# Will this change to a Trainium2 kernel pass its check?

The kernel runs 3 model parts in a row (bertb, ebf, cerebras) on the 8 cores of one Trainium2 chip. It is written with Tile and Bass and kept as a source tree under src/, which a build step joins into one file. The check builds it, runs it in the instruction-level simulator with the race detector on, and compares the outputs with a reference. The source before the change passes.

## The change

~~~diff
--- a/src/common/sems.py
+++ b/src/common/sems.py
@@ -14,7 +14,7 @@
     granted: object
     done: tuple
 ATT = ("sc", "mx", "nm", "rw", "rc", "st", "ex", "av", "mv")
-RX = ("mix0a", "mix0b", "mix0c", "key0", "key1", "val0", "val1", "hand", "seg2", "mix2a", "mix2b", "row2a", "row2b", "sum2a", "sum2b", "out0", "out1", "out2a", "out2b", "kv_free", "hand_free", "cer_free")
+RX = ("mix0a", "mix0b", "mix0c", "key", "val", "hand", "seg2", "mix2a", "mix2b", "row2a", "row2b", "sum2a", "sum2b", "out0", "out1", "out2a", "out2b", "kv_free", "hand_free", "cer_free")
 FIRST = ("pid", "wk", "wq", "wv", "x0", "x1", "x2", "x3", "x4", "vec", "row", "rows0", "xpad", "own", "bcast", "bcast0", "pbpad", "row1", "row2", "vec2", "xs2", "ebf_bias0", "ebf_bias1")
 def alloc(tc):
     new = tc.alloc_semaphore
--- a/src/ebf/attend.py
+++ b/src/ebf/attend.py
@@ -14,8 +14,8 @@
         k, y, t = self.k, self.y, self.k.t
         if pair:
             y.wait(k.nc.tensor, self.done["biased", 2 * pair - 1])
-        if pair in (0, 3):
-            k.nc.tensor.wait_ge(k.s.rx[f"key{pair // 3}"], 16)
+        if pair == 0:
+            k.nc.tensor.wait_ge(k.s.rx["key"], 16)
         for g in range(3):
             for h in (2 * pair, 2 * pair + 1):
                 rows = slice(64 * (h % 2), 64 * (h % 2) + 64)
@@ -58,8 +58,8 @@
         self.done["copy", h] = y.up("act", engine.copy(dst, self.turned(h))) if h % 2 else y.up("dve", engine.tensor_copy(dst, self.turned(h)))
     def product(self, h):
         k, y, t = self.k, self.y, self.k.t
-        if h in (0, 6):
-            k.nc.tensor.wait_ge(k.s.rx[f"val{h // 6}"], 16)
+        if h == 0:
+            k.nc.tensor.wait_ge(k.s.rx["val"], 16)
         y.wait(k.nc.tensor, self.done["copy", h], *([self.done["bank7"]] if h == 8 else []))
         pairs = [(t["probT"][:, h % 2, g, :], t["value_all"][:, 2 * (g % 3) + g // 3, HEAD * h : HEAD * h + HEAD]) for g in range(6)]
         self.done["product", h] = y.up("pe", accumulate(k.nc, k.arena.bank(6, 128, HEAD, HEAD * h), pairs))
--- a/src/ebf/gate.py
+++ b/src/ebf/gate.py
@@ -61,13 +61,17 @@
 def gains(k, y, scaled):
     nc, t = k.nc, k.t
     gain, bias = cols(t["vec"], column("ebf_g_s"), 12), cols(t["vec"], column("ebf_b_s"), 12)
-    y.wait(nc.vector, scaled)
-    y.wait(nc.scalar, scaled)
-    for c in range(7):
-        y.up("dve", nc.vector.tensor_scalar(t["uT"][:, c, :], t["cT"][:, c, :], gain[c], bias[c], ALU.mult, ALU.add))
-    for c in range(7, 12):
-        y.up("act", nc.scalar.activation(out=t["uT"][:, c, :], in_=t["cT"][:, c, :], func=ACT.Identity, bias=bias[c], scale=gain[c]))
-    return y.at("dve"), y.at("act")
+    for engine in (nc.vector, nc.gpsimd, nc.scalar):
+        y.wait(engine, scaled)
+    for c in range(12):
+        out, src = t["uT"][:, c, :], t["cT"][:, c, :]
+        if c < 7:
+            y.up("dve", nc.vector.tensor_scalar(out, src, gain[c], bias[c], ALU.mult, ALU.add))
+        elif c < 10:
+            y.up("pool", nc.gpsimd.tensor_scalar(out, src, gain[c], bias[c], ALU.mult, ALU.add))
+        else:
+            y.up("act", nc.scalar.activation(out=out, in_=src, func=ACT.Identity, bias=bias[c], scale=gain[c]))
+    return y.at("dve"), y.at("pool"), y.at("act")
 def edges(k, y, gained):
     t = k.t
     y.wait(k.nc.vector, *gained)
--- a/src/ebf/hand.py
+++ b/src/ebf/hand.py
@@ -4,7 +4,7 @@
 def norm_rows(k, n):
     nc, s, t = k.nc, k.s, k.t
     m, x = 32, t["y1"][0:32, :]
-    nc.gpsimd.wait_ge(s.tx, 112)
+    nc.gpsimd.wait_ge(s.tx, 80)
     nc.gpsimd.wait_ge(s.dve, n.dve)
     nc.gpsimd.wait_ge(s.act, n.act)
     exchange.gather(k, k.dram["y1_all"][:, :], x, "seg2", "R p f -> S (R p) f")
--- a/src/ebf/norm_in.py
+++ b/src/ebf/norm_in.py
@@ -2,20 +2,25 @@
 from src.common.mm import cols, halves
 from src.common.vec import column
 from src.ebf.config import EPS, LOC
-def emit(k, n):
+def emit(k, y):
     nc, s, t = k.nc, k.s, k.t
     x = t["y0b"][:]
-    nc.vector.wait_ge(s.dve, n.dve)
-    norm.stats(nc, s, n.dve, halves(x), t["stat"], LOC, 16, EPS, t["par"])
-    norm.apply(nc, s, n.dve + 4, n.pool + 1, t["xhat"][:], x, t["stat"], LOC, 16)
-    nc.tensor.wait_ge(s.dve, n.dve + 5)
+    y.wait(nc.vector, y.at("dve"))
+    norm.stats(nc, s, y.n.dve, halves(x), t["stat"], LOC, 16, EPS, t["par"])
+    norm.apply(nc, s, y.n.dve + 4, y.n.pool + 1, t["xhat"][:], x, t["stat"], LOC, 16)
+    y.add(dve=5, pool=1)
+    y.wait(nc.tensor, y.at("dve"))
     transpose.to_psum(nc, s, k.arena, t["xhat"], t["ident"], LOC, (0, 1))
-    nc.vector.wait_ge(s.pe, n.pe + 1)
-    nc.scalar.wait_ge(s.pe, n.pe + 2)
+    y.add(pe=2)
+    nc.vector.wait_ge(s.pe, y.n.pe - 1)
+    nc.scalar.wait_ge(s.pe, y.n.pe)
+    marks = []
     for out, g, b in (("haT", "ebf_g_a", "ebf_b_a"), ("hgT", "ebf_g_g", "ebf_b_g")):
         outs = [t[out][:, c, :] for c in range(6)]
         gain, bias = cols(t["vec"], column(g), 6), cols(t["vec"], column(b), 6)
         transpose.out_dve(nc, s, k.arena, outs, gain, bias, LOC, 0)
         transpose.out_act(nc, s, k.arena, outs, gain, bias, LOC, 1)
-    return n._replace(dve=n.dve + 11, pool=n.pool + 1, act=n.act + 6, pe=n.pe + 2)
+        y.add(dve=3, act=3)
+        marks.append((y.at("dve"), y.at("act")))
+    return marks
 
--- a/src/ebf/project.py
+++ b/src/ebf/project.py
@@ -2,70 +2,49 @@
 from src.common.mm import accumulate, cols, pair
 from src.common.types import ACT, ALU
 from src.common.vec import column
-from src.ebf.config import D, LOC, OWN, own
+from src.ebf.config import LOC, OWN, own
 from src.ebf.plan import B_V
-KEY_DONE = (2, 1, 3, 2, 5, 3)
-KEY_PE = (1, 2, 3, 5, 6, 7)
-VALUE_PE = (4, 8)
-def keys_values(k, n):
+def keys_values(k, y, turned):
     nc, s, t = k.nc, k.s, k.t
-    out, src = t["ha_own"][:, :, 0:OWN].rearrange("p c (g q) -> p c g q", g=3), t["haT"][:].rearrange("p c (g q) -> p c g q", g=3)
-    nc.vector.wait_ge(s.dve, n.dve - 3)
-    nc.vector.wait_ge(s.act, n.act - 3)
-    nc.vector.tensor_copy(out, src[:, :, :, 4:36]).then_inc(s.dve, 1)
     stream.arrived(nc.tensor, s, k.u["ebf_k"])
-    nc.tensor.wait_ge(s.dve, n.dve - 3)
-    nc.tensor.wait_ge(s.act, n.act - 3)
-    for half in range(2):
-        for m in range(3 * half, 3 * half + 3):
-            key(k, n, m)
-        value(k, n, half)
-    return n._replace(pe=n.pe + 8, dve=n.dve + 5, act=n.act + 4)
-def key(k, n, m):
-    nc, s, t = k.nc, k.s, k.t
+    y.wait(nc.tensor, *turned)
+    keys = []
+    for m in range(6):
+        keys.append(key(k, y, m, keys[m - 2] if m >= 2 else None))
+        if m == 0:
+            out, src = t["ha_own"][:, :, 0:OWN].rearrange("p c (g q) -> p c g q", g=3), t["haT"][:].rearrange("p c (g q) -> p c g q", g=3)
+            y.wait(nc.vector, *turned)
+            y.wait(nc.tensor, y.up("dve", nc.vector.tensor_copy(out, src[:, :, :, 4:36])))
+    stream.arrived(nc.tensor, s, k.u["ebf_v"])
+    nc.tensor.wait_ge(s.first["row1"], 48)
+    y.wait(nc.tensor, y.at("pool"))
+    return keys[4:], [value(k, y, b) for b in range(2)]
+def key(k, y, m, free):
+    nc, t = k.nc, k.t
     bias = cols(t["vec"], column("ebf_b_k"), 6)[m]
-    engine, count = (s.act, n.act) if m % 2 else (s.dve, n.dve)
-    ps, w = k.arena.bank(2 + m % 2, 128, OWN), k.u["ebf_k"].tensor
-    free = (engine, count + KEY_DONE[m - 2]) if m >= 2 else None
-    accumulate(nc, ps, [(w[:, c, 128 * m : 128 * m + 128], own(t["haT"][:, c, :])) for c in range(6)], after=free).then_inc(s.pe, 1)
-    dst = t["key_own"][:, m, :]
+    ps, w, dst = k.arena.bank(2 + m % 2, 128, OWN), k.u["ebf_k"].tensor, t["key_own"][:, m, :]
+    there = y.up("pe", accumulate(nc, ps, [(w[:, c, 128 * m : 128 * m + 128], own(t["haT"][:, c, :])) for c in range(6)], after=free))
+    y.wait(nc.scalar if m % 2 else nc.vector, there)
     if m % 2:
-        nc.scalar.wait_ge(s.pe, n.pe + KEY_PE[m])
-        nc.scalar.activation(out=dst, in_=ps, func=ACT.Identity, bias=bias).then_inc(s.act, 1)
-    else:
-        nc.vector.wait_ge(s.pe, n.pe + KEY_PE[m])
-        nc.vector.tensor_scalar(dst, ps, bias, None, ALU.add).then_inc(s.dve, 1)
-def value(k, n, b):
-    nc, s, t = k.nc, k.s, k.t
-    w = k.u["ebf_v"]
-    if b == 0:
-        stream.arrived(nc.tensor, s, w)
-        nc.tensor.wait_ge(s.first["row1"], 48)
-        nc.tensor.wait_ge(s.dve, n.dve + 1)
-        nc.tensor.wait_ge(s.pool, n.pool)
+        return y.up("act", nc.scalar.activation(out=dst, in_=ps, func=ACT.Identity, bias=bias))
+    return y.up("dve", nc.vector.tensor_scalar(dst, ps, bias, None, ALU.add))
+def value(k, y, b):
+    nc, t = k.nc, k.t
     ps, part = pair(k.arena, 6, 128)[:, b], slice(384 * b, 384 * b + 384)
     accumulate(nc, ps, [(t["ones"][:, 0:128], t["rows1"][:, B_V + 384 * b : B_V + 384 * b + 384])], stop=False)
-    accumulate(nc, ps, [(t["ha_own"][:, c, :], w.tensor[:, c, part]) for c in range(6)], start=False).then_inc(s.pe, 1)
+    there = y.up("pe", accumulate(nc, ps, [(t["ha_own"][:, c, :], k.u["ebf_v"].tensor[:, c, part]) for c in range(6)], start=False))
     dst, src = t["value_own"][:, part], pair(k.arena, 6, OWN)[:, b]
-    if b:
-        nc.scalar.wait_ge(s.pe, n.pe + VALUE_PE[b])
-        nc.scalar.copy(dst, src).then_inc(s.act, 1)
-    else:
-        nc.vector.wait_ge(s.pe, n.pe + VALUE_PE[b])
-        nc.vector.tensor_copy(dst, src).then_inc(s.dve, 1)
-def send(k, n):
-    nc, s, t = k.nc, k.s, k.t
-    nc.gpsimd.wait_ge(s.tx, 48)
+    y.wait(nc.scalar if b else nc.vector, there)
+    return y.up("act", nc.scalar.copy(dst, src)) if b else y.up("dve", nc.vector.tensor_copy(dst, src))
+def send(k, y, keys, values):
+    nc, t = k.nc, k.t
+    nc.gpsimd.wait_ge(k.s.tx, 48)
     exchange.granted(k, "kv_free")
-    for i in range(2):
-        nc.gpsimd.wait_ge(s.dve, n.dve - 2 + 2 * i)
-        nc.gpsimd.wait_ge(s.act, n.act - 3 + 2 * i)
-        part = slice(3 * i, 3 * i + 3)
-        to, mine = t["key_all"][:, :, part].rearrange("p r m q -> p r (m q)"), t["key_own"][:, part].rearrange("p m q -> p (m q)")
-        exchange.gather(k, to, mine, f"key{i}", "R p f -> S p R f")
-        nc.gpsimd.wait_ge(s.act if i else s.dve, n.act if i else n.dve - 1)
-        part = slice(384 * i, 384 * i + 384)
-        exchange.gather(k, t["value_all"][:, :, part], t["value_own"][:, part], f"val{i}", "R (g i) f -> S (R i) g f", g=6)
+    y.wait(nc.gpsimd, *keys)
+    to, mine = t["key_all"][:].rearrange("p r m q -> p r (m q)"), t["key_own"][:].rearrange("p m q -> p (m q)")
+    exchange.gather(k, to, mine, "key", "R p f -> S p R f")
+    y.wait(nc.gpsimd, *values)
+    exchange.gather(k, t["value_all"][:], t["value_own"][:], "val", "R (g i) f -> S (R i) g f", g=6)
 def queries(k, n):
     nc, s, t = k.nc, k.s, k.t
     w = k.u["ebf_q"]
--- a/src/schedule.py
+++ b/src/schedule.py
@@ -77,7 +77,7 @@
     nc.sync.wait_ge(s.tx, 48)
     upto = [u.name for u in units].index("ebf_out0") + 1
     stream.load(nc, s, units[2:upto])
-    nc.sync.wait_ge(s.rx["val1"], 16)
+    nc.sync.wait_ge(s.tx, 80)
     stream.load(nc, s, units[upto:])
     flow.run(x1_pads)
     n = norms.norm_m1(k, y.n, bertb_plan.AFTER["down", 1, 23])
@@ -99,17 +99,19 @@
     k.nc.sync.wait_ge(k.s.rx["mix0a"], 16)
     step(10, 11)
 def ebf(k, n, pid):
-    n = norm_in.emit(k, n)
-    n = ebf_project.keys_values(k, n)
-    keys = n.dve
-    ebf_project.send(k, n)
+    y = Tally(k, n)
+    h_a, h_g = norm_in.emit(k, y)
+    keys, values = ebf_project.keys_values(k, y, h_a)
+    ready = y.n.dve
+    ebf_project.send(k, y, keys, values)
+    n = y.n
     n = norms.norm_m0(k, n, bertb_plan.PE_END)
     normed = n.dve
     y = Tally(k, n)
     taps.merge(k, y, 0, 4)
     n = taps.prob_rows(k, y.n)
     rows = k.s.pool, n.pool
-    y = Tally(k, gate.up(k, n, keys, normed))
+    y = Tally(k, gate.up(k, n, ready, normed))
     scaled = gate.scale(k, y)
     y.n = ebf_project.queries(k, y.n)
     queries = y.at("act")
~~~

## Review

The diff merges four key and value gathers into two and changes waits on s.tx, the semaphore of sends. This first look, taken from the hunks at src/schedule.py, asks which steps stand around the changed sync wait and around ebf.

~~~text
$ cat -n src/schedule.py | sed -n '50,129p'
50	    consts.load_id(k.nc, k.s, k.t)
51	    load.first(k)
52	def bertb(k, pid):
53	    nc, s, t = k.nc, k.s, k.t
54	    n = consts.emit(nc, s, Counts(), k.arena, t)
55	    k.regs["half"] = consts.parity(k, n)
56	    early_loads(k, pid)
57	    n = project.frames(k, n)
58	    n = project.emit(k, n)
59	    n = project.half_of_b(k, n)
60	    nc.gpsimd.remote_dma_hostgen_rebase()
61	    y = Tally(k, n)
62	    queries = y.at("pool")
63	    ffn.pads(k, y)
64	    flow = ffn.Flow(k, y, y.at("pool"))
65	    mix.send_segs(k, y)
66	    mix.send_a(k)
67	    attend_order.emit(k, y, queries, flow.beside())
68	    tables.load(k, tables.GELU)
69	    flow.turn(1)
70	    mix.send_b(k)
71	    exchange.grant(k, "kv_free", pe=bertb_plan.AFTER["turn", 1, 0])
72	    x1_pads, rows1 = ffn.late_pads(k, y)
73	    load.late_sync(k)
74	    units = [u for u in k.u.values() if 0 < u.after <= ebf_plan.PE_PROJECT]
75	    stream.load(nc, s, units[:2])
76	    ebf_load.rows(k, rows1[1])
77	    nc.sync.wait_ge(s.tx, 48)
78	    upto = [u.name for u in units].index("ebf_out0") + 1
79	    stream.load(nc, s, units[2:upto])
80	    nc.sync.wait_ge(s.rx["val1"], 16)
81	    stream.load(nc, s, units[upto:])
82	    flow.run(x1_pads)
83	    n = norms.norm_m1(k, y.n, bertb_plan.AFTER["down", 1, 23])
84	    return taps.select(k, n)
85	def early_loads(k, pid):
86	    early = [u for u in k.u.values() if not u.after]
87	    step = lambda lo, hi: stream.load(k.nc, k.s, early[lo:hi])
88	    step(0, 4)
89	    load.rows_sync(k)
90	    load.own_sync(k, pid)
91	    step(4, 6)
92	    vec.load(k.nc, k.s, k.ins, k.t["vec_rows"], 0, 12)
93	    step(6, 8)
94	    vec.load(k.nc, k.s, k.ins, k.t["vec_rows"], 12, None)
95	    cer_load.columns(k, pid)
96	    load.own_last(k, pid)
97	    step(8, 10)
98	    ebf_load.position_bias(k)
99	    k.nc.sync.wait_ge(k.s.rx["mix0a"], 16)
100	    step(10, 11)
101	def ebf(k, n, pid):
102	    n = norm_in.emit(k, n)
103	    n = ebf_project.keys_values(k, n)
104	    keys = n.dve
105	    ebf_project.send(k, n)
106	    n = norms.norm_m0(k, n, bertb_plan.PE_END)
107	    normed = n.dve
108	    y = Tally(k, n)
109	    taps.merge(k, y, 0, 4)
110	    n = taps.prob_rows(k, y.n)
111	    rows = k.s.pool, n.pool
112	    y = Tally(k, gate.up(k, n, keys, normed))
113	    scaled = gate.scale(k, y)
114	    y.n = ebf_project.queries(k, y.n)
115	    queries = y.at("act")
116	    gained = gate.gains(k, y, scaled)
117	    attention = ebf_attend.Attention(k, y, rows)
118	    attention.begin(queries, scaled)
119	    taps.late_pads(k, y, gained)
120	    attention.run(gate.edges(k, y, gained))
121	    exchange.grant(k, "hand_free", dve=y.n.dve)
122	    output.send(k, y.n)
123	    y.n = cer_load.zero(k, y.n)
124	    cer_load.rows(k, y.n, pid)
125	    stream.load(k.nc, k.s, [u for u in k.u.values() if u.after > ebf_plan.PE_PROJECT])
126	    merge.project(k, y)
127	    n = merge.emit(k, y.n)
128	    n = fold.bias_column(k, n)
129	    column = n.dve
~~~

The look answered who stands around: units from upto on are loaded by sync after val1, in the new code after s.tx 80; the units with after above PE_PROJECT are loaded inside ebf, at line 125. From the s.tx waits in the diff, this grep asks for each s.tx wait, each gather, grant and rx name over src.

~~~text
$ grep -rnE '\btx\b|gather\(|\.grant\(|granted\(|rx\[|key[01]|val[01]|send_segs|remote_dma|RX\b' src
src/ebf/hand.py:7:    nc.gpsimd.wait_ge(s.tx, 112)
src/ebf/hand.py:10:    exchange.gather(k, k.dram["y1_all"][:, :], x, "seg2", "R p f -> S (R p) f")
src/ebf/hand.py:26:    exchange.granted(k, "hand_free")
src/ebf/hand.py:29:    exchange.gather(k, to, mine, "hand", "R p f -> S p R f")
src/ebf/project.py:58:    nc.gpsimd.wait_ge(s.tx, 48)
src/ebf/project.py:59:    exchange.granted(k, "kv_free")
src/ebf/project.py:65:        exchange.gather(k, to, mine, f"key{i}", "R p f -> S p R f")
src/ebf/project.py:68:        exchange.gather(k, t["value_all"][:, :, part], t["value_own"][:, part], f"val{i}", "R (g i) f -> S (R i) g f", g=6)
src/ebf/attend.py:18:            k.nc.tensor.wait_ge(k.s.rx[f"key{pair // 3}"], 16)
src/ebf/attend.py:62:            k.nc.tensor.wait_ge(k.s.rx[f"val{h // 6}"], 16)
src/schedule.py:60:    nc.gpsimd.remote_dma_hostgen_rebase()
src/schedule.py:65:    mix.send_segs(k, y)
src/schedule.py:71:    exchange.grant(k, "kv_free", pe=bertb_plan.AFTER["turn", 1, 0])
src/schedule.py:77:    nc.sync.wait_ge(s.tx, 48)
src/schedule.py:80:    nc.sync.wait_ge(s.rx["val1"], 16)
src/schedule.py:99:    k.nc.sync.wait_ge(k.s.rx["mix0a"], 16)
src/schedule.py:121:    exchange.grant(k, "hand_free", dve=y.n.dve)
src/schedule.py:143:    exchange.grant(k, "cer_free", dve=n.dve)
src/common/exchange.py:5:    k.nc.gpsimd.remote_dma_broadcast_einops(out, in_, remote_sem=k.s.rx[sem], local_sem=k.s.tx, rearrange=pattern)
src/common/exchange.py:6:def gather(k, out, in_, sem, pattern, **sizes):
src/common/exchange.py:7:    k.nc.gpsimd.remote_dma_broadcast_einops(out, in_, remote_sem=k.s.rx[sem], local_sem=k.s.tx, repeat=pattern, sizes=sizes or None)
src/common/exchange.py:13:    k.nc.gpsimd.remote_sem_update_broadcast(remote_sem=k.s.rx[sem], local_sem=k.s.granted)
src/common/exchange.py:14:def granted(k, sem):
src/common/exchange.py:15:    k.nc.gpsimd.wait_ge(k.s.rx[sem], ARRIVED)
src/common/exchange.py:23:            k.nc.gpsimd.remote_dma(
src/common/exchange.py:24:                out_ap=out, in_ap=in_, remote_sem=k.s.rx[sem], local_sem=k.s.sent, pid=to.pnc, routing_id=to.rid, dma_engine_mask=mask
src/common/exchange.py:31:            k.nc.gpsimd.wait_ge(k.s.rx[sem], count * sum(engines(r) for r in range(N_CORE)))
src/common/exchange.py:40:    k.nc.gpsimd.wait_ge(k.s.tx, ARRIVED * broadcasts)
src/common/sems.py:12:    tx: object
src/common/sems.py:17:RX = ("mix0a", "mix0b", "mix0c", "key0", "key1", "val0", "val1", "hand", "seg2", "mix2a", "mix2b", "row2a", "row2b", "sum2a", "sum2b", "out0", "out1", "out2a", "out2b", "kv_free", "hand_free", "cer_free")
src/common/sems.py:29:        rx={k: new(f"rx_{k}") for k in RX},
src/common/sems.py:30:        tx=new("tx"),
src/cerebras/mlp.py:19:    nc.vector.wait_ge(s.rx["row2" + "ab"[i]], 16)
src/cerebras/mlp.py:99:    nc.tensor.wait_ge(s.rx["sum2" + "ab"[i]], 16)
src/cerebras/project.py:18:    nc.tensor.wait_ge(s.rx["hand"], 16)
src/cerebras/project.py:20:    nc.vector.wait_ge(s.rx["hand"], 16)
src/cerebras/attend.py:36:    exchange.granted(k, "cer_free")
src/cerebras/attend.py:39:        exchange.gather(k, t["mix_all"][:, :, part], t["mix_own"][:, part], sem, "R p f -> S p R f")
src/cerebras/load.py:37:    k.nc.sync.wait_ge(k.s.rx["seg2"], 16)
src/cerebras/out.py:16:        nc.tensor.wait_ge(s.rx["mix2a" if i == 0 else "mix2b"], 16)
(43 lines in all)
~~~

The grep answered: s.tx is waited on in hand.py, project.py, schedule.py and exchange.py line 40, where the count is a parameter. From that line, this look asks what the wait at line 40 is and who passes broadcasts.

~~~text
$ cat -n src/common/exchange.py | sed -n '1,50p'
1	from concourse import replica_groups as groups
2	N_CORE = 8
3	ARRIVED = 16
4	def scatter(k, out, in_, sem, pattern):
5	    k.nc.gpsimd.remote_dma_broadcast_einops(out, in_, remote_sem=k.s.rx[sem], local_sem=k.s.tx, rearrange=pattern)
6	def gather(k, out, in_, sem, pattern, **sizes):
7	    k.nc.gpsimd.remote_dma_broadcast_einops(out, in_, remote_sem=k.s.rx[sem], local_sem=k.s.tx, repeat=pattern, sizes=sizes or None)
8	def grant(k, sem, pe=0, dve=0):
9	    if pe:
10	        k.nc.gpsimd.wait_ge(k.s.pe, pe)
11	    if dve:
12	        k.nc.gpsimd.wait_ge(k.s.dve, dve)
13	    k.nc.gpsimd.remote_sem_update_broadcast(remote_sem=k.s.rx[sem], local_sem=k.s.granted)
14	def granted(k, sem):
15	    k.nc.gpsimd.wait_ge(k.s.rx[sem], ARRIVED)
16	def arms(k):
17	    for arm in k.nc.gpsimd.switch_core_id(n=128):
18	        rank = arm.logical % N_CORE
19	        phys = groups.logical_to_physical_core_id(arm.logical - rank)
20	        to = type(arm.pa).from_phys(phys)
21	        mask = groups.get_dma_mask_from_physical(arm.pa.phys, phys)
22	        def send(out, in_, sem):
23	            k.nc.gpsimd.remote_dma(
24	                out_ap=out, in_ap=in_, remote_sem=k.s.rx[sem], local_sem=k.s.sent, pid=to.pnc, routing_id=to.rid, dma_engine_mask=mask
25	            )
26	        yield rank, send
27	def collect(k, sem, count, done, buffer):
28	    k.nc.gpsimd.clobber_nop([k.nc.gpsimd.lower_ap(buffer[:])])
29	    for arm in k.nc.gpsimd.switch_core_id(n=128):
30	        if arm.logical % N_CORE == 0:
31	            k.nc.gpsimd.wait_ge(k.s.rx[sem], count * sum(engines(r) for r in range(N_CORE)))
32	    k.nc.gpsimd.nop().then_inc(done, 1)
33	def close(k, n, done):
34	    for sem, count in ((k.s.pe, n.pe), (k.s.act, n.act), (k.s.dve, n.dve)):
35	        k.nc.gpsimd.wait_ge(sem, count)
36	    k.nc.gpsimd.nop().then_inc(done, 1)
37	def leave(k, broadcasts, sends):
38	    for arm in k.nc.gpsimd.switch_core_id(n=128):
39	        k.nc.gpsimd.wait_ge(k.s.sent, engines(arm.logical % N_CORE) * sends)
40	    k.nc.gpsimd.wait_ge(k.s.tx, ARRIVED * broadcasts)
41	    k.nc.gpsimd.wait_ge(k.s.granted, ARRIVED * 3)
42	def engines(rank):
43	    return 16 if rank < 4 else 8
~~~

Line 40 waits for s.tx of 16 times broadcasts, at the leave of the kernel, and the definition does not show who passes broadcasts. This grep follows leave, scatter and gather to their callers: which number is passed, and how many broadcasts are there?

~~~text
$ grep -rnE 'leave|scatter|exchange\.|BROADCASTS|broadcasts|sends|switch_core_id|send_a|send_b' src
src/ebf/output.py:6:    for rank, to_rank0 in exchange.arms(k):
src/ebf/hand.py:10:    exchange.gather(k, k.dram["y1_all"][:, :], x, "seg2", "R p f -> S (R p) f")
src/ebf/hand.py:26:    exchange.granted(k, "hand_free")
src/ebf/hand.py:29:    exchange.gather(k, to, mine, "hand", "R p f -> S p R f")
src/ebf/project.py:59:    exchange.granted(k, "kv_free")
src/ebf/project.py:65:        exchange.gather(k, to, mine, f"key{i}", "R p f -> S p R f")
src/ebf/project.py:68:        exchange.gather(k, t["value_all"][:, :, part], t["value_own"][:, part], f"val{i}", "R (g i) f -> S (R i) g f", g=6)
src/schedule.py:66:    mix.send_a(k)
src/schedule.py:70:    mix.send_b(k)
src/schedule.py:71:    exchange.grant(k, "kv_free", pe=bertb_plan.AFTER["turn", 1, 0])
src/schedule.py:121:    exchange.grant(k, "hand_free", dve=y.n.dve)
src/schedule.py:143:    exchange.grant(k, "cer_free", dve=n.dve)
src/schedule.py:145:    exchange.collect(k, "out0", output.SENDS, k.s.done[0], k.dram["y0"])
src/schedule.py:146:    exchange.close(k, n, k.s.done[0])
src/schedule.py:155:    exchange.collect(k, "out1", ebf_output.SENDS, k.s.done[1], k.dram["y1"])
src/schedule.py:159:        exchange.collect(k, "out2" + "ab"[i], 1, k.s.done[1], k.t[f"y2_all{i}"])
src/schedule.py:160:    exchange.leave(k, 15, output.SENDS + ebf_output.SENDS + 2)
src/common/exchange.py:4:def scatter(k, out, in_, sem, pattern):
src/common/exchange.py:17:    for arm in k.nc.gpsimd.switch_core_id(n=128):
src/common/exchange.py:29:    for arm in k.nc.gpsimd.switch_core_id(n=128):
src/common/exchange.py:37:def leave(k, broadcasts, sends):
src/common/exchange.py:38:    for arm in k.nc.gpsimd.switch_core_id(n=128):
src/common/exchange.py:39:        k.nc.gpsimd.wait_ge(k.s.sent, engines(arm.logical % N_CORE) * sends)
src/common/exchange.py:40:    k.nc.gpsimd.wait_ge(k.s.tx, ARRIVED * broadcasts)
src/cerebras/output.py:6:    for rank, to_rank0 in exchange.arms(k):
src/cerebras/mlp.py:79:    exchange.scatter(k, t["sum_all"][:, :, i, :], t["part"][:, i, :], "sum2" + "ab"[i], "R p (S c) -> S p R c")
src/cerebras/attend.py:36:    exchange.granted(k, "cer_free")
src/cerebras/attend.py:39:        exchange.gather(k, t["mix_all"][:, :, part], t["mix_own"][:, part], sem, "R p f -> S p R f")
src/cerebras/out.py:25:        exchange.gather(k, t["row_all"][:, :, i, :].bitcast(F32), t["row_own"][:, i, :].bitcast(F32), "row2" + "ab"[i], "R p f -> S p R f")
src/bertb/mix.py:12:    scatter(k, slice(0, 128), slice(64, LOC), "mix0a")
src/bertb/mix.py:13:def send_a(k):
src/bertb/mix.py:15:    scatter(k, slice(0, 64), slice(0, 64), "mix0b")
src/bertb/mix.py:16:def send_b(k):
src/bertb/mix.py:18:    scatter(k, slice(64, 128), slice(0, 64), "mix0c")
src/bertb/mix.py:19:def scatter(k, rows, cols, sem):
src/bertb/mix.py:20:    exchange.scatter(k, k.t["recv"][rows, :, cols], k.t["send"][rows, :, cols], sem, "R p S f -> S p R f")
src/bertb/output.py:6:    for rank, to_rank0 in exchange.arms(k):
~~~

Line 160 passes 15; the senders are mix.py, project.py, hand.py and three sites in cerebras. The diff leaves that literal. Hazards open: end count of tx, sync reload at tx 80, gains on pool, moved counts. This look, from line 160, asks how often each sender is called.

~~~text
$ cat -n src/schedule.py | sed -n '126,166p'
126	    merge.project(k, y)
127	    n = merge.emit(k, y.n)
128	    n = fold.bias_column(k, n)
129	    column = n.dve
130	    n = mlp.norm_m(k, n)
131	    normed = n.dve
132	    n = fold.keys_queries(k, n, column, 3)
133	    n = mlp.turn(k, n, normed)
134	    before_up = n
135	    mlp.up(k, n, n.dve)
136	    n = fold.weights(k, n, "kq", ebf_plan.PE_NORM_M + 1)
137	    n = mlp.down(k, before_up._replace(dve=n.dve))
138	    n = hand.norm_rows(k, n)
139	    normed = n.dve
140	    n = fold.values(k, n, 1)
141	    n = hand.send(k, n, normed)
142	    n = fold.weights(k, n, "v", ebf_plan.PE_HAND + 1)
143	    exchange.grant(k, "cer_free", dve=n.dve)
144	    ebf_output.send(k, n)
145	    exchange.collect(k, "out0", output.SENDS, k.s.done[0], k.dram["y0"])
146	    exchange.close(k, n, k.s.done[0])
147	    return n
148	def cerebras(k, n, pid):
149	    n = cer_load.masks(k, n)
150	    cer_load.residual(k, pid)
151	    n = cer_project.emit(k, n)
152	    n = cer_attend.emit(k, n)
153	    n = cer_out.emit(k, n)
154	    n = cer_mlp.emit(k, n)
155	    exchange.collect(k, "out1", ebf_output.SENDS, k.s.done[1], k.dram["y1"])
156	    for i in range(2):
157	        n = cer_mlp.total(k, n, i)
158	        cer_output.send(k, n, i)
159	        exchange.collect(k, "out2" + "ab"[i], 1, k.s.done[1], k.t[f"y2_all{i}"])
160	    exchange.leave(k, 15, output.SENDS + ebf_output.SENDS + 2)
161	def store(nc, tc, pid, pairs):
162	    with tc.If(pid == 0):
163	        for out, src in pairs:
164	            nc.sync.dma_start(out=out, in_=src)
~~~

The grep showed a gather at src/cerebras/attend.py line 39 behind an indented loop whose head was not printed. This look, from that line, asks how many passes the loop makes, since every pass adds 16 to s.tx.

~~~text
$ cat -n src/cerebras/attend.py | sed -n '28,44p'
28	        nc.scalar.wait_ge(s.pe, n.pe + 4 + u)
29	        nc.scalar.copy(t["prob2T"][:, u].rearrange("p i q -> p (i q)"), k.arena.bank16(5 + u, 128, T)).then_inc(s.act, 1)
30	    for u, (a, _) in enumerate(TILES):
31	        nc.tensor.wait_ge(s.act, n.act + 4 + u)
32	        values = lambda i: t["vc"][:, i, 128 * a : 128 * a + 128]
33	        accumulate(nc, k.arena.bank(u, 128, 128), [(values(i), t["prob2T"][:, u, i, :]) for i in range(2)]).then_inc(s.pe, 1)
34	        nc.vector.wait_ge(s.pe, n.pe + 7 + u)
35	        nc.vector.tensor_copy(t["mix_own"][:, 128 * u : 128 * u + 128], k.arena.bank(u, 128, 128)).then_inc(s.dve, 1)
36	    exchange.granted(k, "cer_free")
37	    for part, sem, dve in ((slice(0, 256), "mix2a", 11), (slice(256, 384), "mix2b", 12)):
38	        nc.gpsimd.wait_ge(s.dve, n.dve + dve)
39	        exchange.gather(k, t["mix_all"][:, :, part], t["mix_own"][:, part], sem, "R p f -> S p R f")
40	    return n._replace(pe=n.pe + 9, dve=n.dve + 12, act=n.act + 6)
~~~

The scatter at src/cerebras/mlp.py line 79 and the gather at src/cerebras/out.py line 25 take an index i whose range is not yet printed. This grep, from those lines, asks over which range i runs and how their functions are called.

~~~text
$ grep -rnE '^def |for i in|range\(2\)|mlp\.|out\.|exchange\.' src/cerebras
src/cerebras/config.py:9:def head_a(rank):
src/cerebras/output.py:3:def send(k, n, i):
src/cerebras/output.py:6:    for rank, to_rank0 in exchange.arms(k):
src/cerebras/mlp.py:15:def normed(k, n, i):
src/cerebras/mlp.py:25:def turn(k, n, i):
src/cerebras/mlp.py:43:def up(k, n, i):
src/cerebras/mlp.py:49:    for b in range(2):
src/cerebras/mlp.py:56:def down(k, n, i):
src/cerebras/mlp.py:60:    for b in range(2):
src/cerebras/mlp.py:79:    exchange.scatter(k, t["sum_all"][:, :, i, :], t["part"][:, i, :], "sum2" + "ab"[i], "R p (S c) -> S p R c")
src/cerebras/mlp.py:80:def emit(k, n):
src/cerebras/mlp.py:91:def total(k, n, i):
src/cerebras/project.py:6:def transposed(k, name, bank):
src/cerebras/project.py:8:    for a in range(2):
src/cerebras/project.py:11:def emit(k, n):
src/cerebras/project.py:37:    for i in range(2):
src/cerebras/plan.py:15:def early(arena):
src/cerebras/plan.py:24:def tensors(arena):
src/cerebras/plan.py:53:def units(ins, pid):
src/cerebras/plan.py:61:        out.append(Unit(f"cerebras_{name}", [128, 12, 256], parts, PE_PROJECT + 2 * i + 2))
src/cerebras/plan.py:63:    out.append(Unit("cerebras_o", [128, 12, COLS], by_chunks(rows("o"), 6), PE_NORM))
src/cerebras/plan.py:64:    for b in range(2):
src/cerebras/plan.py:65:        out.append(Unit(f"cerebras_up{b}", [128, 6, HID], by_chunks(rows("up")[:, 6 * b : 6 * b + 6], 3), PE_SUM))
src/cerebras/plan.py:66:    for b in range(2):
src/cerebras/plan.py:67:        out.append(Unit(f"cerebras_down{b}", [128, 6, 768], by_chunks(rows("down")[:, :, 768 * b : 768 * b + 768], 3), PE_SUM))
src/cerebras/fold.py:6:def bias_column(k, n):
src/cerebras/fold.py:10:def keys_queries(k, n, dve, bank):
src/cerebras/fold.py:16:        for a in range(2):
src/cerebras/fold.py:24:def values(k, n, bank):
src/cerebras/fold.py:35:def weights(k, n, names, pe):
src/cerebras/attend.py:7:def emit(k, n):
src/cerebras/attend.py:25:        for i in range(2):
src/cerebras/attend.py:33:        accumulate(nc, k.arena.bank(u, 128, 128), [(values(i), t["prob2T"][:, u, i, :]) for i in range(2)]).then_inc(s.pe, 1)
src/cerebras/attend.py:36:    exchange.granted(k, "cer_free")
src/cerebras/attend.py:39:        exchange.gather(k, t["mix_all"][:, :, part], t["mix_own"][:, part], sem, "R p f -> S p R f")
src/cerebras/load.py:6:def columns(k, pid):
src/cerebras/load.py:12:def zero(k, n):
src/cerebras/load.py:16:def rows(k, n, pid):
src/cerebras/load.py:23:def masks(k, n):
src/cerebras/load.py:27:    for i in range(2):
(45 lines in all)
~~~

The last results showed two gathers in attend.py, mix2a and mix2b, and one leave with 15 at schedule.py line 160; the grep gave mlp.py emit at line 80 without its body. From there this look asks how often the function holding the scatter of line 79 runs.

~~~text
$ cat -n src/cerebras/mlp.py | sed -n '54,112p'
54	        pairs, free = [(w(c), t["h4T"][:, c, rows]) for c in range(12)], (s.act, act + h - 2) if h >= 3 else None
55	        hidden.chunk(k, k.arena.bank(UP[h % 3], 128, 128), pairs, free, pe + h + 1, t["hid4T"][:, h, rows], ACT.Gelu_apprx_tanh, bias[h])
56	def down(k, n, i):
57	    nc, s, t = k.nc, k.s, k.t
58	    pe, act, dve = n.pe + PE["down"][i], n.act + ACT_AT["down"][i], n.dve + DVE["down"][i]
59	    nc.tensor.wait_ge(s.act, n.act + ACT_AT["up"][i] + 6)
60	    for b in range(2):
61	        stream.arrived(nc.tensor, s, k.u[f"cerebras_down{b}"])
62	    hid = lambda h: t["hid4T"][:, h, 128 * i : 128 * i + 128]
63	    for j in range(4):
64	        if j == 3:
65	            nc.tensor.wait_ge(s.dve, dve + 1)
66	        elif j == 0 and i:
67	            nc.tensor.wait_ge(s.dve, dve)
68	        w, ps = k.u[f"cerebras_down{j // 2}"].tensor, k.arena.bank(DOWN[j], 128, 384)
69	        accumulate(nc, ps, [(hid(h), w[:, h, 384 * (j % 2) : 384 * (j % 2) + 384]) for h in range(6)]).then_inc(s.pe, 1)
70	        dst = t["part"][:, i, 384 * j : 384 * j + 384]
71	        if j % 2:
72	            nc.scalar.wait_ge(s.pe, pe + j + 1)
73	            nc.scalar.copy(dst, ps).then_inc(s.act, 1)
74	        else:
75	            nc.vector.wait_ge(s.pe, pe + j + 1)
76	            nc.vector.tensor_copy(dst, ps).then_inc(s.dve, 1)
77	    nc.gpsimd.wait_ge(s.dve, dve + 2)
78	    nc.gpsimd.wait_ge(s.act, act + 2)
79	    exchange.scatter(k, t["sum_all"][:, :, i, :], t["part"][:, i, :], "sum2" + "ab"[i], "R p (S c) -> S p R c")
80	def emit(k, n):
81	    normed(k, n, 0)
82	    warm(k, 1, 10)
83	    turn(k, n, 0)
84	    normed(k, n, 1)
85	    up(k, n, 0)
86	    turn(k, n, 1)
87	    down(k, n, 0)
88	    up(k, n, 1)
89	    down(k, n, 1)
90	    return n._replace(pe=n.pe + END["pe"], act=n.act + END["act"], dve=n.dve + END["dve"], pool=n.pool + END["pool"])
91	def total(k, n, i):
92	    nc, s, t = k.nc, k.s, k.t
93	    ps = k.arena.bank(6 + i, 128, COLS)
94	    nc.tensor.wait_ge(s.dve, n.dve)
95	    nc.tensor.wait_ge(s.act, n.act)
96	    bias = (t["ones"][:, 0:128], t["rows2"][:, B_DOWN : B_DOWN + COLS])
97	    accumulate(nc, ps, [(t["ident"][:], t["row_own"][:, i, 0:COLS]), bias], stop=False)
98	    warm(k, 1, 2)
99	    nc.tensor.wait_ge(s.rx["sum2" + "ab"[i]], 16)
100	    accumulate(nc, ps, [(t["ident"][:], t["sum_all"][:, r, i, :]) for r in range(8)], start=False).then_inc(s.pe, 1)
101	    nc.vector.wait_ge(s.pe, n.pe + 1)
102	    nc.vector.tensor_copy(t["y2"][0:64, i, :], ps[0:64]).then_inc(s.dve, 1)
103	    nc.scalar.wait_ge(s.pe, n.pe + 1)
104	    nc.scalar.copy(t["y2"][64:128, i, :], ps[64:128]).then_inc(s.act, 1)
105	    return n._replace(pe=n.pe + 1, dve=n.dve + 1, act=n.act + 1)
~~~

Lines 87 and 89 of mlp.py call down twice, so sum2a and sum2b give two broadcasts. For the sum at leave the row2 gathers of src/cerebras/out.py line 25, printed by the earlier grep, remain: how many passes does its loop make?

~~~text
$ cat -n src/cerebras/out.py | sed -n '1,40p'
1	from src.cerebras.config import COLS, head_a
2	from src.cerebras.plan import B_O
3	from src.common import exchange, stream, tables
4	from src.common.mm import accumulate, warm
5	from src.common.types import F32
6	def emit(k, n):
7	    nc, s, t = k.nc, k.s, k.t
8	    w = k.u["cerebras_o"]
9	    bank = lambda i: k.arena.bank(3 + i, 128, COLS)
10	    nc.tensor.wait_ge(s.first["xs2"], 16)
11	    for i in range(2):
12	        accumulate(nc, bank(i), [(t["ident"][:], t["xs2"][:, i, :]), (t["ones"][:, 0:128], t["rows2"][:, B_O : B_O + COLS])], stop=False)
13	    stream.arrived(nc.tensor, s, w)
14	    warm(k, 7, 7)
15	    for i in range(2):
16	        nc.tensor.wait_ge(s.rx["mix2a" if i == 0 else "mix2b"], 16)
17	        heads = [(t["mix_all"][:, 2 * j + i, 128:256], w.tensor[:, 3 * j + 1, :]) for j in range(4)]
18	        heads += [(t["mix_all"][:, r, 256 * i : 256 * i + 128], w.tensor[:, head_a(r), :]) for r in range(8)]
19	        accumulate(nc, bank(i), heads, start=False).then_inc(s.pe, 1)
20	        nc.vector.wait_ge(s.pe, n.pe + i + 1)
21	        nc.vector.bn_stats(out=t["row_own"][:, i, COLS:].bitcast(F32), in_=bank(i)).then_inc(s.dve, 1)
22	        nc.scalar.wait_ge(s.dve, n.dve + i + 1)
23	        nc.scalar.copy(t["row_own"][:, i, 0:COLS], bank(i)).then_inc(s.act, 1)
24	        nc.gpsimd.wait_ge(s.act, n.act + i + 1)
25	        exchange.gather(k, t["row_all"][:, :, i, :].bitcast(F32), t["row_own"][:, i, :].bitcast(F32), "row2" + "ab"[i], "R p f -> S p R f")
26	    tables.load(k, tables.GELU)
27	    return n._replace(pe=n.pe + 2, dve=n.dve + 2, act=n.act + 2)
~~~

The two passes at lines 15 to 25 of out.py give two more broadcasts, so every sender is counted. Open is whether one broadcast of the doubled size still adds 16. From gather's call in exchange.py, this grep asks where the library defines the primitive and its limits.

~~~text
$ grep -rnE 'remote_dma_broadcast_einops|def remote_dma_broadcast|hostgen_rebase|local_sem.*(16|inc)' lib/concourse
(library or docs, not printed)
~~~

The grep pointed to lib/concourse/bass.py lines 811 to 867 for the primitive, with a fixed local increment named elsewhere. This look reads there for what one call adds to the local and the remote semaphore and whether the payload size changes it or is refused.

~~~text
$ cat -n lib/concourse/bass.py | sed -n '808,875p'
(library or docs, not printed)
~~~

The stub wrapper in bass.py forwards to compiled code and does not show the increment or a size limit; that stays open. For two other hazards, this grep takes gained and the stream.load of schedule.py line 81: who consumes the gains marks, and what does a load wait for?

~~~text
$ grep -rnE 'gained|late_pads|\.after\b|stream\.load|def load|def wait|def up|def at|def add|"ebf_|PE_PROJECT' src
src/ebf/norm_in.py:15:    for out, g, b in (("haT", "ebf_g_a", "ebf_b_a"), ("hgT", "ebf_g_g", "ebf_b_g")):
src/ebf/mlp.py:21:    gain, bias = cols(t["vec"], column("ebf_g_m"), 6), cols(t["vec"], column("ebf_b_m"), 6)
src/ebf/mlp.py:27:def up(k, n, dve):
src/ebf/mlp.py:29:    bias = cols(t["vec"], column("ebf_b_mup"), 12)
src/ebf/mlp.py:33:        w = k.u[f"ebf_up{h // 6}"]
src/ebf/mlp.py:49:        w = k.u[f"ebf_down{h // 6}"]
src/ebf/project.py:16:    stream.arrived(nc.tensor, s, k.u["ebf_k"])
src/ebf/project.py:26:    bias = cols(t["vec"], column("ebf_b_k"), 6)[m]
src/ebf/project.py:28:    ps, w = k.arena.bank(2 + m % 2, 128, OWN), k.u["ebf_k"].tensor
src/ebf/project.py:40:    w = k.u["ebf_v"]
src/ebf/project.py:71:    w = k.u["ebf_q"]
src/ebf/project.py:73:    bias = cols(t["vec"], column("ebf_b_q"), 6)
src/ebf/merge.py:10:    w = k.u["ebf_o"]
src/ebf/merge.py:11:    bias = cols(t["vec"], column("ebf_b_o"), 6)
src/ebf/merge.py:66:        stream.arrived(nc.tensor, s, k.u[f"ebf_merge{i}"])
src/ebf/merge.py:70:        w = k.u[f"ebf_merge{c // 6}"].tensor[:, c % 6]
src/ebf/gate.py:8:def up(k, n, ready, bank4):
src/ebf/gate.py:10:    bias = cols(t["vec"], column("ebf_b_in"), 24)
src/ebf/gate.py:17:        w = k.u[f"ebf_in{h // 6}"]
src/ebf/gate.py:63:    gain, bias = cols(t["vec"], column("ebf_g_s"), 12), cols(t["vec"], column("ebf_b_s"), 12)
src/ebf/gate.py:71:def edges(k, y, gained):
src/ebf/gate.py:73:    y.wait(k.nc.vector, *gained)
src/ebf/plan.py:7:def attend_flow():
src/ebf/plan.py:20:PE_PROJECT = PE_ATTEND + len(ATTEND)
src/ebf/plan.py:21:PE_MERGE = PE_PROJECT + 9
src/ebf/plan.py:73:    w = lambda name, c0, c1: ins[f"ebf_w_{name}"][:, c0:c1].rearrange("(k p) n -> p k n", p=128)
src/ebf/plan.py:74:    rows = lambda name, r0, r1: ins[f"ebf_w_{name}"][r0:r1, :].rearrange("(k p) n -> p k n", p=128)
src/ebf/plan.py:78:        return Unit(f"ebf_bias{b}", [LOC, 6, D], parts[0:2], AFTER[(("score", 3), ("turn", 11))[b]], parts[2])
src/ebf/plan.py:79:    part = lambda b, done, *own: Unit(f"ebf_in{b}", [128, 6, D], by_chunks(w("in", D * b, D * b + D), 3), PE_GATE + done, (), *own)
src/ebf/plan.py:82:        Unit("ebf_k", [128, 6, D], by_chunks(w("k", 0, D), 3), PE_KEYS + 7),
src/ebf/plan.py:85:        Unit("ebf_v", [128, 6, D], by_chunks(w("v", 0, D), 3), PE_GATE, (), (A.WORK + 4608, attended)),
src/ebf/plan.py:87:        Unit("ebf_q", [128, 6, D], by_chunks(w("q", 0, D), 3), PE_ATTEND),
src/ebf/plan.py:91:        out.append(Unit(f"ebf_out{b}", [128, 6, D], by_chunks(rows("out", D * b, D * b + D), 3), PE_PROJECT + 3))
src/ebf/plan.py:92:    out.append(Unit("ebf_o", [128, 6, D], by_chunks(w("o", 0, D), 3), PE_MERGE))
src/ebf/plan.py:94:        out.append(Unit(f"ebf_merge{b}", [128, 6, D], by_chunks(rows("merge", D * b, D * b + D), 3), PE_NORM_M))
src/ebf/plan.py:96:        out.append(Unit(f"ebf_up{b}", [128, 6, D], by_chunks(w("mup", D * b, D * b + D), 3), PE_UP + 6 * b + 6))
src/ebf/plan.py:98:        out.append(Unit(f"ebf_down{b}", [128, 6, D], by_chunks(rows("mdown", D * b, D * b + D), 3), PE_HAND))
src/ebf/conv.py:23:        stream.arrived(k.nc.tensor, k.s, k.u[f"ebf_out{b}"])
src/ebf/conv.py:25:        w = lambda c: k.u[f"ebf_out{c // 6}"].tensor[:, c % 6, 128 * m : 128 * m + 128]
src/ebf/conv.py:29:    bias = cols(k.t["vec"], column("ebf_b_out"), 6)
(92 lines in all)
~~~

The grep, which printed 38 of its 92 lines, showed edges unpacking the gains marks at gate.py line 73, but neither late_pads nor stream.load; those stay open. The closing wait is for 15 broadcasts against 13 sent. Does the check stop there?

## Verdict

1. The change merges the gathers key0, key1, val0, val1 (project.py lines 60 to 68, two passes of two) into key and val, so this step sends 2 broadcasts instead of 4.
2. Broadcasts before: bertb/mix.py 3 (mix0a, mix0b, mix0c), project.py 4, hand.py 2 (seg2, hand), cerebras/attend.py 2 (lines 37 to 39), out.py 2 (lines 15 to 25), mlp.py 2 (down called at lines 87 and 89). 3+4+2+2+2+2 = 15, the number passed at schedule.py line 160.
3. After: 3+2+2+2+2+2 = 13. The diff lowers the seg2 wait from 112 to 80 (16 times 5), but leaves line 160 alone.
4. exchange.py line 40 makes gpsimd wait for s.tx of 16*15 = 240. At 16 for each broadcast s.tx ends at 16*13 = 208. The grep of src showed local_sem=k.s.tx in scatter and gather alone; grants raise granted and remote_dma raises sent. Nothing can supply the last 32, so gpsimd waits for ever.
5. Still open: the 16 for each broadcast at the larger size, which the wrapper in bass.py does not show; the sync reload now behind tx 80 instead of val1; the pool part of gains, whose marks gate.py line 73 waits on while late_pads was not read; the counts inside norm_in. A race there would likely be reported first, but none is shown.
6. The missing 32 weighs most: deadlock.

Forecast: deadlock.

## The check

~~~text
tile_stack_bertb_ebf_cerebras.py: 49 modules, 2308 lines
E   concourse.bass_interp.DeadlockException: Deadlock detected!
Core 0 deadlocked waiting for Sem97 (barrier_Pool_Activation_PE_DVE_SP_release), sem=0 is_ge 1 in I-7123
Core 0 deadlocked waiting for Sem97 (barrier_Pool_Activation_PE_DVE_SP_release), sem=0 is_ge 1 in I-7121
Core 0 deadlocked waiting for Sem97 (barrier_Pool_Activation_PE_DVE_SP_release), sem=0 is_ge 1 in I-7125
Core 0 deadlocked waiting for Sem165 (tx), sem=208 is_ge 240 in I-6768
Core 0 deadlocked waiting for Sem97 (barrier_Pool_Activation_PE_DVE_SP_release), sem=0 is_ge 1 in I-7127
(cores stuck: [0, 1, 2, 3, 4, 5, 6, 7]; every core's waits and its program are in check.log)
1 failed
~~~

## Finding the cause

The output showed the run stopping on tx at 208 against 240, with all eight cores stuck; 208 over 13 broadcasts is 16 for each. This patch lowers the closing count to the broadcasts left. Does the check then pass, the race detector included?

The message names Sem165 (tx), sem=208 is_ge 240, on core 0, and all 8 cores are stuck. The wait is src/common/exchange.py line 40, ARRIVED * broadcasts, with ARRIVED = 16 and 15 passed by src/schedule.py in the line exchange.leave(k, 15, ...), printed before the change at line 160; 16*15 = 240. The new send in src/ebf/project.py issues one gather for key and one for val instead of key0, key1, val0 and val1, so the broadcasts are mix.py 3, project.py 2, hand.py 2, cerebras/attend.py 2, out.py 2 and mlp.py 2, which is 13, and 16*13 = 208. The change lowered the tx wait of seg2 to 80 but left the closing literal. The barrier waits of the other engines likely only follow from gpsimd never arriving.

~~~diff
--- a/src/schedule.py
+++ b/src/schedule.py
@@ -159,7 +159,7 @@
         n = cer_mlp.total(k, n, i)
         cer_output.send(k, n, i)
         exchange.collect(k, "out2" + "ab"[i], 1, k.s.done[1], k.t[f"y2_all{i}"])
-    exchange.leave(k, 15, output.SENDS + ebf_output.SENDS + 2)
+    exchange.leave(k, 13, output.SENDS + ebf_output.SENDS + 2)
 def store(nc, tc, pid, pairs):
     with tc.If(pid == 0):
         for out, src in pairs:
~~~

The closing wait becomes 16*13 = 208, which tx reached in the failed run, so the deadlock should end. The run had got as far as the closing wait with the race detector on and no race reported, so the outputs likely match and the check likely passes.

~~~text
tile_stack_bertb_ebf_cerebras.py: 49 modules, 2308 lines
Relative error of output 0 in the simulator: 3.541e-03
Relative error of output 1 in the simulator: 5.656e-03
Relative error of output 2 in the simulator: 6.472e-03
1 passed
~~~

## Why

The change replaces the gathers key0, key1, val0 and val1 in src/ebf/project.py with one for key and one for val, so 13 broadcasts raise tx instead of 15. The call exchange.leave(k, 15, ...) in src/schedule.py stayed, and src/common/exchange.py line 40 multiplies that number by ARRIVED, 16, giving a gpsimd wait for 240. The failed run stopped with tx at 208, which is 16*13, and all eight cores stuck. Changing only the literal to 13 made the check pass, which isolates this cause.

In these runs, the kernel passed where the number given to exchange.leave equalled the broadcasts issued on tx, 15 before the change and 13 after the patch, and deadlocked where it stood at 15 against 13 issued.

Read before the verdict: src/schedule.py:50-129, src/common/exchange.py:1-50, src/schedule.py:126-166, src/cerebras/attend.py:28-44, src/cerebras/mlp.py:54-112, src/cerebras/out.py:1-40, lib/concourse/bass.py:808-875.
